# Will this change to a Trainium2 kernel pass its check?

The kernel runs 3 model parts in a row (gpt2xl, stablelm, starcoder3) on the 8 cores of one Trainium2 chip. It is written with Tile and Bass and kept as a source tree under src/, which a build step joins into one file. The check builds it, runs it in the instruction-level simulator with the race detector on, and compares the outputs with a reference. The source before the change passes.

## The change

~~~diff
--- a/src/common/exchange.py
+++ b/src/common/exchange.py
@@ -26,7 +26,7 @@
                               dma_engine_mask=peer.peer_dma_mask)
             else:
                 cc.wait_entry_barrier(synchronizes=[out])
-                cc.wait_inc(sem, sum(p.peer_dma_mask.bit_count() for p in peers), acquire=[out])
+                cc.wait_inc(sem, sum(p.peer_dma_mask.bit_count() for p in peers), acquire=[out[1:8]])
         m.nc.sync.dma_start(out[0], src)
 def opened(m, outs, sems):
     return m.tc.collective(replica_groups=CHIP, sems=sems, shared_outs=outs)
--- a/src/gpt2xl/exchanges.py
+++ b/src/gpt2xl/exchanges.py
@@ -5,7 +5,7 @@
         hi = lo + 16 * (blocks[1] - blocks[0])
         x.scatter(m.mixown[lo:hi, :, :], m.mix[half][:, blocks[0]:blocks[1], :], "R (S a) i f -> S (i a) R f")
 def gather_h2(m, x):
-    for dst, src in zip(m.h2T, (m.h2own[:, 0, 0:c.CUT], m.h2own[:, 0, c.CUT:], m.h2own[:, 1])):
+    for dst, src in zip(m.h2T, (m.h2own[:, 1, 0:c.CUT], m.h2own[:, 1, c.CUT:], m.h2own[:, 0])):
         x.gather(dst.rearrange("p r k t -> p r (k t)"), src.rearrange("p k t -> p (k t)"), "R p f -> S p R f")
 def scatter_part(m, x, b):
     x.scatter(m.recv[b], m.part[b % 2], "R (S a) n -> S (R a) n")
--- a/src/gpt2xl/plan.py
+++ b/src/gpt2xl/plan.py
@@ -3,9 +3,9 @@
 def place(m):
     p = m.arena.place
     m.hT = [p(f"hT{h}", "D", h * 9984, [128, c.KT, c.HALF]) for h in range(2)]
-    tiles = ((0, c.CUT), (5376, c.KT - c.CUT), (9984, c.KT))
+    tiles = ((9984, c.CUT), (15360, c.KT - c.CUT), (0, c.KT))
     m.h2T = [p(f"h2T{i}", "D", at, [128, 8, n, 48]) for i, (at, n) in enumerate(tiles)]
-    m.recv = [p(f"recv{b}", "D", b * 3200, [128, c.D]) for b in range(c.BLOCKS)]
+    m.recv = [p(f"recv{b}", "D", at, [128, c.D]) for b, at in enumerate((9984, 13184, 0, 3200, 6400, 9600))]
     m.wqk = [p(f"wqk{i}", "E", 3328 * i, [128, c.KT, 128]) for i in range(3)]
     m.wv = p("wv", "E", 9984, [128, c.KT, 192])
     m.w24 = p("w24", "E", 14976, [128, c.KT, 192])
--- a/src/gpt2xl/up.py
+++ b/src/gpt2xl/up.py
@@ -2,7 +2,7 @@
 from src.gpt2xl import config as c
 ACT = mybir.ActivationFunctionType
 def tokens(m, half, k):
-    if half:
+    if not half:
         return m.h2T[2][:, :, k, :]
     return m.h2T[0][:, :, k, :] if k < c.CUT else m.h2T[1][:, :, k - c.CUT, :]
 def leave(m, s, half, f, bank, read):
@@ -13,12 +13,12 @@
     mark = m.act.tick(m.nc.scalar.activation(dst, src, ACT.Gelu_apprx_tanh, bias=m.cols1[:, 56 + f:57 + f]))
     bank.freed = (mark,)
     s.last(m.act, bank.f32, hid, m.cols1)
-def run(m, s, half, banks, after_first=None):
-    for group in ((0, 1, 2, 3), (4, 5, 6)) if not half else [(f,) for f in range(c.FT)]:
+def run(m, s, half, banks, groups, after_first=None):
+    for group in groups:
         marks = {}
         for ks in (range(c.CUT), range(c.CUT, c.KT)):
             for f in group:
-                bank = banks[(c.FT * half + f) % len(banks)]
+                bank = banks[f % len(banks)]
                 w = m.wup[:, :, 128 * f:128 * f + 128] if f < 6 else m.wup6
                 if not ks[0]:
                     m.pe.wait(*bank.freed)
@@ -26,10 +26,10 @@
                     inst = m.nc.tensor.matmul(bank.f32[:, 0:c.HALF], w[:, k, :], tokens(m, half, k), start=k == 0, stop=k == c.KT - 1)
                 marks[f] = m.pe.tick(inst)
                 s.last(m.pe, bank.f32, m.wup if f < 6 else m.wup6)
-            s.last(m.pe, *(m.h2T[2:] if half else m.h2T[0:1 + (ks[0] > 0)]))
+            s.last(m.pe, *(m.h2T[0:1 + (ks[0] > 0)] if half else m.h2T[2:]))
             if after_first and ks[0]:
                 after_first(marks[group[0]])
                 after_first = None
         for f in group:
-            leave(m, s, half, f, banks[(c.FT * half + f) % len(banks)], marks[f])
+            leave(m, s, half, f, banks[f % len(banks)], marks[f])
 
--- a/src/schedule.py
+++ b/src/schedule.py
@@ -59,11 +59,9 @@
     def loads_of_the_next(mark):
         weights(m, s, [(m.wd2, "stablelm_w_down")], mark)
         hidden2.up_weights(m, s)
-        keys3.load(m, s, m.V3, "v_past")
-    with section(m, "up0") as s:
-        up.run(m, s, 0, m.bank[0:4], loads_of_the_next)
+        down2.load_selectors(m, s)
     with section(m, "up1") as s:
-        up.run(m, s, 1, m.bank[0:4])
+        up.run(m, s, 1, m.bank[0:4], ((0, 1, 2, 3), (4, 5, 6)), loads_of_the_next)
 def block(m, x, b, banks, before=None):
     with section(m, f"down{b}") as s:
         if before:
@@ -72,81 +70,90 @@
     exchanges.scatter_part(m, x, b)
 def gpt2xl_down(m, x):
     low, high = m.bank[0:4], m.bank[4:8]
-    block(m, x, 0, high, lambda s: project3.load(m, s))
-    block(m, x, 1, low, lambda s: down2.load_selectors(m, s))
-    block(m, x, 2, high)
-    centred = {}
-    def sums(s):
+    block(m, x, 0, high)
+    block(m, x, 1, low)
+    with section(m, "up0") as s:
+        up.run(m, s, 0, high, [(f,) for f in range(4)])
         mark = finish.run(m, s, (0, 1), low, c2.STATS, enter2.statistics(m, s))
-        centred[0] = enter2.centre(m, s, mark)
-    block(m, x, 3, low, sums)
-    with section(m, "turn2") as s:
-        enter2.turn(m, s, centred[0], m.bank[0])
+        centred = enter2.centre(m, s, mark)
+        up.run(m, s, 0, high, [(f,) for f in range(4, 7)])
+        enter2.turn(m, s, centred, low[0])
     enter2.gather(m, x)
     exchanges.send_y0(m, x)
-    block(m, x, 4, high, lambda s: project3.key_value_weights(m, s))
-    block(m, x, 5, low)
 def ahead(m, x):
+    low, high = m.bank[0:4], m.bank[4:8]
+    block(m, x, 5, high)
+    block(m, x, 2, low, lambda s: project3.load(m, s))
     with section(m, "ahead") as s:
+        ready = ahead2.hidden(m, s, m.bank[4:7])
+        first = ahead2.down(m, s, 0, (m.bank[7], m.bank[0]), ready)
+        second = ahead2.down(m, s, 1, m.bank[1:3], ready)
+        first(s)
+    enter3.gather_parts(m, x, 0)
+    with section(m, "ahead_b") as s:
+        second(s)
+    enter3.gather_parts(m, x, 1)
+    block(m, x, 3, high, lambda s: enter3.selectors(m, s))
+    block(m, x, 4, low)
+    m.todo.add(hidden2.units(m, m.bank[5:8]) + down2.units(m, (m.bank[7], m.bank[5], m.bank[6])))
+def starcoder3_enter(m, x):
+    with section(m, "rows3") as s:
+        mark = enter3.sums(m, s, m.bank[4])
         weights(m, s, [(m.wo3, "starcoder3_w_o")])
+        m.todo.fill(s)
+        mark = enter3.spread(m, s, mark, m.bank[0])
+        m.todo.fill(s)
+        mark = enter3.centre(m, s, mark, m.bank[0])
+        h3 = enter3.turn(m, s, mark, m.bank[1])
         wide = lambda name: m.ins["starcoder3_" + name][None, :].partition_broadcast(24)
         m.stream.load(s, m.b3w, [(m.b3w[:, a:a + n], wide(name)) for a, name, n in ((0, "b_q", 384), (384, "b_k", 32), (416, "b_v", 32))])
-        ready = ahead2.hidden(m, s, m.bank[4:7])
-        ahead2.down(m, s, 0, (m.bank[7], m.bank[0]), ready)
-    enter3.gather_parts(m, x, 0)
-    with section(m, "ahead_b") as s:
-        ahead2.down(m, s, 1, m.bank[1:3], ready)
-    enter3.gather_parts(m, x, 1)
-    m.todo.add(hidden2.units(m, m.bank[5:8]) + down2.units(m, (m.bank[7], m.bank[5], m.bank[6])))
+        project3.run(m, s, h3, m.bank[2])
+def starcoder3_wait(m, x):
+    project3.scatter(m, x)
+    down2.scatter_a(m, x)
     with section(m, "finish_b") as s:
+        m.todo.fill(s, 2)
+        finish.run(m, s, (2, 3, 4, 5), m.bank[0:4], c1.CHUNKS)
         m.todo.fill(s, 3)
-        finish.run(m, s, (2, 3, 4, 5), m.bank[0:4], c1.CHUNKS)
-        enter3.selectors(m, s)
-        m.todo.fill(s, 4)
-def starcoder3_enter(m, x):
-    down2.scatter_a(m, x)
     exchanges.gather_rest(m, x)
-    with section(m, "rows3") as s:
-        mark = enter3.sums(m, s, m.bank[4])
-        enter3.own_columns(m, s, mark)
+    exchanges.store_y0(m)
+    with section(m, "own3") as s:
+        enter3.own_columns(m, s)
         m.stream.load(s, m.bo3w, [(m.bo3w, m.ins["starcoder3_b_o"][None, :].partition_broadcast(24))])
-        m.todo.fill(s)
-        mark = enter3.centre(m, s, enter3.spread(m, s, mark, m.bank[0]), m.bank[0])
-        m.todo.fill(s)
-        project3.run(m, s, enter3.turn(m, s, mark, m.bank[1]), m.bank[2])
-    project3.scatter(m, x)
-    exchanges.store_y0(m)
-    with section(m, "wait3") as s:
-        m.todo.fill(s, 6)
-        m.todo.flush(s)
-    assert not m.todo.units
-    for n in range(2):
-        down2.scatter_b(m, x, n)
+        m.todo.fill(s, 3)
 def starcoder3_attend(m, x):
     past, new = m.bank[1:3], m.bank[3]
     with section(m, "scores3") as s:
+        turned = rotary3.key(m, s)
+        views, marks = scores3.past_scores(m, s, rotary3.query(m, s, m.bank[0]), past)
+        m.todo.fill(s)
+        new_mark = scores3.new_scores(m, s, rotary3.key_columns(m, s, m.bank[4], turned), new)
+        m.todo.flush(s)
         m.act.tick(m.nc.scalar.activation(m.warm, m.minus_half, mybir.ActivationFunctionType.Exp))
         s.last(m.act, m.warm, m.minus_half)
-        turned = rotary3.key(m, s)
-        views, marks = scores3.past_scores(m, s, rotary3.query(m, s, m.bank[0]), past)
-        new_mark = scores3.new_scores(m, s, rotary3.key_columns(m, s, m.bank[4], turned), new)
-        m.sp.wait(new_mark)
+        keys3.load(m, s, m.V3, "v_past", new_mark)
     exchanges.store_rest(m)
     with section(m, "values3") as s:
         mark = scores3.minus_max(m, s, views, marks, new_mark, new, past, m.bank[0])
+        m.todo.fill(s)
         marks = scores3.exponentials(m, s, views, mark, new, past)
-        values3.run(m, s, marks, m.bank[4], m.bank[5])
+        m.todo.fill(s, 3)
+        values3.run(m, s, marks, m.bank[4], m.bank[0])
+        m.todo.flush(s)
     values3.gather(m, x)
-    with section(m, "finish2") as s:
-        down2.finish(m, s, m.bank[0])
+    for n in range(2):
+        down2.scatter_b(m, x, n)
+    with section(m, "warm3") as s:
         warm.keep(m, s, m.bank[7], 8)
-    down2.send(m, x)
 def starcoder3_leave(m, x):
     with section(m, "output3") as s:
         output3.run(m, s, m.bank[6])
     output3.gather(m, x)
+    with section(m, "finish2") as s:
+        down2.finish(m, s, m.bank[0])
+    down2.send(m, x)
+    output3.store(m)
     down2.store(m)
-    output3.store(m)
 def phase(m, sems, outs, *stages):
     with exchange.opened(m, outs, sems) as cc:
         x = exchange.Phase(m, cc)
@@ -163,6 +170,7 @@
     phase(m, 5, [m.mixown, m.K24, m.V24], gpt2xl_attention)
     phase(m, 3, m.h2T, gpt2xl_middle)
     gpt2xl_up(m)
-    phase(m, 13, [*m.recv, m.h1T, m.y0all, m.p16, m.p8], gpt2xl_down, ahead)
-    phase(m, 12, [m.recvA, m.recvB, m.q72, m.kn, m.vn, m.mixall, m.y0rest, m.y1a, m.y1b, m.y2], starcoder3_enter, starcoder3_attend, starcoder3_leave)
+    phase(m, 5, [*m.recv[0:2], m.h1T, m.y0all], gpt2xl_down)
+    phase(m, 8, [*m.recv[2:6], m.p16, m.p8], ahead, starcoder3_enter)
+    phase(m, 12, [m.recvA, m.recvB, m.q72, m.kn, m.vn, m.mixall, m.y0rest, m.y1a, m.y1b, m.y2], starcoder3_wait, starcoder3_attend, starcoder3_leave)
 
--- a/src/stablelm/ahead.py
+++ b/src/stablelm/ahead.py
@@ -34,6 +34,8 @@
     chains = [[(m.hidA[0:c.frows(f), f, :], m.wd2[0:c.frows(f), f, a:a + 512], 0) for f in range(c.FT)] + residual(m, slice(0, 64), a)
               for a in (1024 * n, 1024 * n + 512)]
     outs, mark = gemm.beside(m, s, c.NA, 512, banks, chains, ready[0], later={3: ready[1]})
-    for g, line in enumerate((m.dve, m.act)):
-        flip.copied(m, s, line, m.partA[n][:, 512 * g:512 * g + 512], outs[g], mark, banks[g])
+    def follow(s):
+        for g, line in enumerate((m.dve, m.act)):
+            flip.copied(m, s, line, m.partA[n][:, 512 * g:512 * g + 512], outs[g], mark, banks[g])
+    return follow
 
--- a/src/stablelm/enter.py
+++ b/src/stablelm/enter.py
@@ -24,10 +24,10 @@
     mark = m.pe.tick(inst)
     s.last(m.pe, m.xhatl, m.ident, bank.f32)
     gain, bias = (m.cols2[:, a:a + 16].unsqueeze(2).to_broadcast([128, 16, 16]) for a in (0, 16))
-    m.dve.wait(mark)
     for j in range(2):
         part = ps.rearrange("p (k j a) -> p j k a", k=16, j=2)[:, j]
-        tmp = m.gained[:, j, :].rearrange("p (k a) -> p k a", k=16)
+        tmp = m.gained.rearrange("p (k a) -> p k a", k=16)
+        m.dve.wait(mark)
         mark = m.dve.tick(nc.vector.tensor_tensor(tmp, part, gain, ALU.mult))
         m.dve.wait(mark)
         mark = m.dve.tick(nc.vector.tensor_tensor(m.h1own[j], tmp, bias, ALU.add))
--- a/src/stablelm/plan.py
+++ b/src/stablelm/plan.py
@@ -7,14 +7,14 @@
     m.wgu = p("wgu", "C", 40960, [128, c.KT, 128])
     m.wd2 = p("wd2", "A", 0, [128, c.FT, c.D])
     m.sel = p("sel", "G", 14976, [96, c.NA + c.NB])
-    m.xhatl = p("xhatl", "D", 2048, [96, c.D])
-    m.gained = p("gained", "D", 0, [128, 2, 256], F32)
+    m.xhatl = p("xhatl", "E", 8192, [96, c.D])
+    m.gained = p("gained", "E", 12288, [128, 256], F32)
     m.h1own = [p(f"h1own{j}", "G", 13952 + 512 * j, [128, c.KT, 16]) for j in range(2)]
-    m.h1T = p("h1T", "F", 11136, [128, 16, 256])
-    m.siluA = p("siluA", "F", 3072, [128, c.FT, c.NA], F32)
+    m.h1T = p("h1T", "E", 0, [128, 16, 256])
+    m.siluA = p("siluA", "F", 11136, [128, c.FT, c.NA], F32)
     m.hidA = p("hidA", "B", 41504, [128, c.FT, c.NA])
     m.partA = [p(f"partA{n}", "F", 2048 * n, [64, c.D // 2]) for n in range(2)]
-    m.recvA = p("recvA", "F", 4736, [64, c.D])
+    m.recvA = p("recvA", "F", 12672, [64, c.D])
     m.hid2 = p("hid2", "G", 0, [128, c.FT, c.NB])
     m.silu = [p(f"silu{i}", "G", 1536 + 512 * i, [128, c.NB], F32) for i in range(2)]
     m.part2 = [p(f"part2{n}", "B", 2048 * n, [128, 1024]) for n in range(2)]
--- a/src/starcoder3/enter.py
+++ b/src/starcoder3/enter.py
@@ -7,10 +7,10 @@
     x.gather(m.p16[:, 1024 * n:1024 * n + 1024], m.partA[n][1:33:2, :], "R p n -> S (R p) n")
     x.gather(m.p8[64 * n:64 * n + 64, :], m.partA[n][33:49:2, :], "R p n -> S (R p) n")
 def selectors(m, s):
-    src = m.ident.rearrange("p (g t) -> p g t", g=4).unsqueeze(2).to_broadcast([128, 4, 4, 32])
-    mark = m.dve.tick(m.nc.vector.tensor_copy(m.spread.rearrange("p g (h t) -> p g h t", h=4), src))
-    s.last(m.dve, m.spread, m.ident)
-    return mark
+    for n, to in enumerate(m.spread):
+        src = m.ident[:, 64 * n:64 * n + 64].rearrange("p (g t) -> p g t", g=2).unsqueeze(2).to_broadcast([128, 2, 4, 32])
+        m.dve.tick(m.nc.vector.tensor_copy(to.rearrange("p g (h t) -> p g h t", h=4), src))
+    s.last(m.dve, *m.spread, m.ident)
 def sums(m, s, bank):
     m.pe.wait(*bank.freed)
     for g in range(4):
@@ -37,9 +37,9 @@
     at = 0
     for g, n in enumerate((2, 2, 1, 1)):
         out, src = bank.f32[:, at:at + 6 * n].rearrange("p (i n) -> p i n", n=6), m.st3.unsqueeze(1).to_broadcast([128, n, 6])
-        inst, at = m.nc.tensor.matmul(out, m.spread[:, g, :], src, start=not g, stop=False, skip_group_check=True), at + 6 * n
+        inst, at = m.nc.tensor.matmul(out, m.spread[g // 2][:, g % 2, :], src, start=not g, stop=False, skip_group_check=True), at + 6 * n
     mark = m.pe.tick(inst)
-    s.last(m.pe, m.spread, m.st3, bank.f32)
+    s.last(m.pe, *m.spread, m.st3, bank.f32)
     return mark
 def centre(m, s, mark, bank):
     m.dve.wait(mark)
@@ -48,8 +48,8 @@
     s.last(m.dve, m.mv3, bank.f32)
     root, _ = norm.scales(m, s, m.mv3, c.EPS, mark, bias=False)
     return norm.centred(m, s, m.dve, m.xhat3, m.x3, m.mv3, root)
-def own_columns(m, s, ready):
-    whole = m.stream.load(s, m.x3w, [(m.x3w[:, 512 * g:512 * g + 512], m.x3[c.tokens(g % 4), :]) for g in range(6)], ready, reads=(m.x3,))
+def own_columns(m, s):
+    whole = m.stream.load(s, m.x3w, [(m.x3w[:, 512 * g:512 * g + 512], m.x3[c.tokens(g % 4), :]) for g in range(6)], reads=(m.x3,))
     m.stream.load(s, m.x3own, [(m.x3own, m.x3w[:, bass.ds(m.pid * 384, 384)])], whole, reads=(m.x3w,))
 def turn(m, s, ready, bank):
     nc = m.nc
--- a/src/starcoder3/plan.py
+++ b/src/starcoder3/plan.py
@@ -6,10 +6,10 @@
     m.Kn = p("Kn", "E", 0, [128, c.PAIRS, c.NJ, 128])
     m.V3 = p("V3", "E", 0, [128, c.PAIRS, c.NJ, 128])
     m.w3 = p("w3", "B", 0, [128, c.KT, 448])
-    m.w3s = p("w3s", "F", 0, [128, 2, c.KT, 32])
+    m.w3s = p("w3s", "E", 13312, [128, 2, c.KT, 32])
     m.b3w = p("b3w", "B", 42272, [24, 448])
-    m.p16 = p("p16", "D", 0, [128, c.DIN])
-    m.p8 = p("p8", "D", 4096, [128, c.DIN // 2])
+    m.p16 = p("p16", "D", 12800, [128, c.DIN])
+    m.p8 = p("p8", "D", 16896, [128, c.DIN // 2])
     m.wo3 = p("wo3", "B", 21504, [128, c.KT, 384])
     m.gb3 = p("gb3", "K", 1408, [128, 12, 4])
     m.stage3 = p("stage3", "H", 1024, [12, 512])
@@ -19,41 +19,41 @@
 def enter(m, p):
     m.x3w = m.nc.dram_tensor("x3w", [c.T, c.D], BF16)[:, :]
     m.arena.whole[m.x3w.tensor.name] = m.x3w
+    m.x3 = p("x3", "D", 12800, [128, 512])
+    m.xhat3 = p("xhat3", "D", 13824, [128, 512])
+    m.gained3 = p("gained3", "D", 14848, [128, c.KT, 24], F32)
+    m.h3T = p("h3T", "D", 17152, [128, c.KT, 24])
+    m.spread = [p("spread0", "G", 13952, [128, 2, 128], F32), p("spread1", "D", 18944, [128, 2, 128], F32)]
+    m.st3 = p("st3", "K", 1952, [128, 6], F32)
+    m.mv3 = p("mv3", "K", 2272, [128, 4], F32)
+    m.q3 = p("q3", "B", 0, [24, 448], F32)
+    m.q3low = p("q3low", "B", 1792, [24, 448], F32)
+def attention(m, p):
+    m.q72 = p("q72", "F", 16768, [72, 128], F32)
+    m.kn = p("kn", "F", 17280, [3, 256], F32)
+    m.vn = p("vn", "F", 18304, [3, 256], F32)
+    m.mixall = p("mixall", "B", 39936, [128, 8, 72])
+    m.y2 = p("y2", "E", 0, [24, 8, 384])
+    m.y3low = p("y3low", "H", 3712, [24, 384], F32)
     m.y3 = p("y3", "D", 0, [24, 384])
     m.x3own = p("x3own", "D", 1024, [24, 384])
-    m.gained3 = p("gained3", "D", 4096, [128, c.KT, 24], F32)
-    m.x3 = p("x3", "D", 16640, [128, 512])
-    m.xhat3 = p("xhat3", "D", 17664, [128, 512])
-    m.spread = p("spread", "D", 10496, [128, 4, 128], F32)
-    m.st3 = p("st3", "K", 1952, [128, 6], F32)
-    m.mv3 = p("mv3", "K", 2272, [128, 4], F32)
-    m.h3T = p("h3T", "B", 39936, [128, c.KT, 24])
-    m.q3 = p("q3", "D", 8192, [24, 448], F32)
-    m.q3low = p("q3low", "H", 3712, [24, 448], F32)
-def attention(m, p):
-    m.y2 = p("y2", "E", 0, [24, 8, 384])
-    m.y3low = p("y3low", "H", 3712, [24, 384], F32)
-    m.mixc = p("mixc", "D", 18432, [128, 24, 24])
-    m.q72 = p("q72", "H", 0, [72, 128], F32)
-    m.kn = p("kn", "H", 512, [3, 256], F32)
-    m.vn = p("vn", "H", 1536, [3, 256], F32)
-    m.mixall = p("mixall", "H", 2560, [128, 8, 72])
-    m.vnb = p("vnb", "D", 12544, [3, 256])
-    m.turn = [p(f"turn{i}", "D", 13056 + 512 * i, [72, 128], F32) for i in range(2)]
+    m.turn = [p(f"turn{i}", "D", 6912 + 512 * i, [72, 128], F32) for i in range(2)]
     m.turn += [p(f"turn{i}", "D", i * 1024, [3, 256], F32) for i in (2, 3)]
-    m.qr = p("qr", "D", 14080, [72, 128])
-    m.kr = p("kr", "D", 14336, [3, 256])
-    m.qT3 = p("qT3", "D", 14848, [128, 72])
-    m.kT3 = p("kT3", "D", 15008, [128, 2, 3])
-    m.mx3 = [p(f"mx3{i}", "D", 15040 + 160 * i, [128, 72]) for i in range(3)]
-    m.snb = p("snb", "D", 15520, [3, 72])
-    m.diag = p("diag", "D", 15680, [72, 72])
-    m.neg72 = p("neg72", "D", 15840, [72, 1], F32)
-    m.bo3w = p("bo3w", "D", 15872, [24, 384])
-    m.P3 = p("P3", "D", 6400, [128, c.NJ, c.NS])
-    m.pnew = p("pnew", "D", 8000, [3, 72])
-    m.mixT3 = p("mixT3", "D", 9984, [128, 72])
-    m.rs = p("rs", "D", 10144, [128, 72], F32)
+    m.P3 = p("P3", "D", 4096, [128, c.NJ, c.NS])
+    m.pnew = p("pnew", "D", 5696, [3, 72])
+    m.mixT3 = p("mixT3", "D", 5856, [128, 72])
+    m.rs = p("rs", "D", 6016, [128, 72], F32)
+    m.vnb = p("vnb", "D", 6400, [3, 256])
+    m.qr = p("qr", "D", 7936, [72, 128])
+    m.kr = p("kr", "D", 9984, [3, 256])
+    m.qT3 = p("qT3", "D", 10496, [128, 72])
+    m.kT3 = p("kT3", "D", 10656, [128, 2, 3])
+    m.mx3 = [p(f"mx3{i}", "D", 10688 + 160 * i, [128, 72]) for i in range(3)]
+    m.snb = p("snb", "D", 11168, [3, 72])
+    m.diag = p("diag", "D", 11328, [72, 72])
+    m.neg72 = p("neg72", "D", 11488, [72, 1], F32)
+    m.bo3w = p("bo3w", "D", 11520, [24, 384])
+    m.mixc = p("mixc", "D", 14848, [128, 24, 24])
     m.cosb = p("cosb", "K", 3040, [72, 64])
     m.sinb = p("sinb", "K", 3168, [72, 64])
     m.ss = p("ss", "K", 3296, [72, 2, 64], F32)
--- a/src/starcoder3/project.py
+++ b/src/starcoder3/project.py
@@ -2,11 +2,12 @@
 from src.starcoder3 import config as c
 def load(m, s):
     short = [m.ins["starcoder3_" + n].rearrange("(g p j) n -> p g (j n)", g=6, j=4) for n in ("w_k", "w_v")]
-    m.stream.load(s, m.w3s, [(m.w3s[:, i].rearrange("p (g j) n -> p g (j n)", j=4), w) for i, w in enumerate(short)])
+    ready = m.stream.load(s, m.w3s, [(m.w3s[:, i].rearrange("p (g j) n -> p g (j n)", j=4), w) for i, w in enumerate(short)])
     w_q = m.ins["starcoder3_w_q"].rearrange("(g p j) n -> p g j n", g=6, j=4)
     m.stream.load(s, m.w3, [(m.w3[:, 4 * g:4 * g + 4, 0:384], w_q[:, g]) for g in range(6)])
-def key_value_weights(m, s):
-    m.pool.settle()
+    key_value_weights(m, s, ready)
+def key_value_weights(m, s, ready):
+    m.pool.wait(ready)
     for i in range(2):
         m.pool.tick(m.nc.gpsimd.tensor_copy(m.w3[:, :, 384 + 32 * i:416 + 32 * i], m.w3s[:, i]))
     s.last(m.pool, m.w3, m.w3s)
~~~

## Review

The change moves tiles in regions B, D, E, F, G and H, splits one phase into two, narrows an acquire to out[1:8], and reorders sections. The first question is how src/schedule.py orders the stages and sections before the change.

~~~text
$ cat -n src/schedule.py | sed -n '80,159p'
80	        mark = finish.run(m, s, (0, 1), low, c2.STATS, enter2.statistics(m, s))
81	        centred[0] = enter2.centre(m, s, mark)
82	    block(m, x, 3, low, sums)
83	    with section(m, "turn2") as s:
84	        enter2.turn(m, s, centred[0], m.bank[0])
85	    enter2.gather(m, x)
86	    exchanges.send_y0(m, x)
87	    block(m, x, 4, high, lambda s: project3.key_value_weights(m, s))
88	    block(m, x, 5, low)
89	def ahead(m, x):
90	    with section(m, "ahead") as s:
91	        weights(m, s, [(m.wo3, "starcoder3_w_o")])
92	        wide = lambda name: m.ins["starcoder3_" + name][None, :].partition_broadcast(24)
93	        m.stream.load(s, m.b3w, [(m.b3w[:, a:a + n], wide(name)) for a, name, n in ((0, "b_q", 384), (384, "b_k", 32), (416, "b_v", 32))])
94	        ready = ahead2.hidden(m, s, m.bank[4:7])
95	        ahead2.down(m, s, 0, (m.bank[7], m.bank[0]), ready)
96	    enter3.gather_parts(m, x, 0)
97	    with section(m, "ahead_b") as s:
98	        ahead2.down(m, s, 1, m.bank[1:3], ready)
99	    enter3.gather_parts(m, x, 1)
100	    m.todo.add(hidden2.units(m, m.bank[5:8]) + down2.units(m, (m.bank[7], m.bank[5], m.bank[6])))
101	    with section(m, "finish_b") as s:
102	        m.todo.fill(s, 3)
103	        finish.run(m, s, (2, 3, 4, 5), m.bank[0:4], c1.CHUNKS)
104	        enter3.selectors(m, s)
105	        m.todo.fill(s, 4)
106	def starcoder3_enter(m, x):
107	    down2.scatter_a(m, x)
108	    exchanges.gather_rest(m, x)
109	    with section(m, "rows3") as s:
110	        mark = enter3.sums(m, s, m.bank[4])
111	        enter3.own_columns(m, s, mark)
112	        m.stream.load(s, m.bo3w, [(m.bo3w, m.ins["starcoder3_b_o"][None, :].partition_broadcast(24))])
113	        m.todo.fill(s)
114	        mark = enter3.centre(m, s, enter3.spread(m, s, mark, m.bank[0]), m.bank[0])
115	        m.todo.fill(s)
116	        project3.run(m, s, enter3.turn(m, s, mark, m.bank[1]), m.bank[2])
117	    project3.scatter(m, x)
118	    exchanges.store_y0(m)
119	    with section(m, "wait3") as s:
120	        m.todo.fill(s, 6)
121	        m.todo.flush(s)
122	    assert not m.todo.units
123	    for n in range(2):
124	        down2.scatter_b(m, x, n)
125	def starcoder3_attend(m, x):
126	    past, new = m.bank[1:3], m.bank[3]
127	    with section(m, "scores3") as s:
128	        m.act.tick(m.nc.scalar.activation(m.warm, m.minus_half, mybir.ActivationFunctionType.Exp))
129	        s.last(m.act, m.warm, m.minus_half)
130	        turned = rotary3.key(m, s)
131	        views, marks = scores3.past_scores(m, s, rotary3.query(m, s, m.bank[0]), past)
132	        new_mark = scores3.new_scores(m, s, rotary3.key_columns(m, s, m.bank[4], turned), new)
133	        m.sp.wait(new_mark)
134	    exchanges.store_rest(m)
135	    with section(m, "values3") as s:
136	        mark = scores3.minus_max(m, s, views, marks, new_mark, new, past, m.bank[0])
137	        marks = scores3.exponentials(m, s, views, mark, new, past)
138	        values3.run(m, s, marks, m.bank[4], m.bank[5])
139	    values3.gather(m, x)
140	    with section(m, "finish2") as s:
141	        down2.finish(m, s, m.bank[0])
142	        warm.keep(m, s, m.bank[7], 8)
143	    down2.send(m, x)
144	def starcoder3_leave(m, x):
145	    with section(m, "output3") as s:
146	        output3.run(m, s, m.bank[6])
147	    output3.gather(m, x)
148	    down2.store(m)
149	    output3.store(m)
150	def phase(m, sems, outs, *stages):
151	    with exchange.opened(m, outs, sems) as cc:
152	        x = exchange.Phase(m, cc)
153	        for stage in stages:
154	            stage(m, x)
155	        assert x.used == sems, x.used
156	def run(m):
157	    prologue(m)
158	    front.run(m)
159	    with section(m, "vectors") as s:
~~~

The next question: where are the section, the settle, tick and wait helpers and the stream defined?

~~~text
$ grep -rnE '^(class|def|    def) ' src/common
src/common/flip.py:4:def transposes(m, s, src, tiles, banks, split, *ready):
src/common/flip.py:21:def scaled(m, s, flipped, dst, gains, biases, *free, first=None):
src/common/flip.py:37:def copied(m, s, line, dst, ps, mark, bank, *free):
src/common/norm.py:4:def stats(m, s, src, chunks, st, mv, ready, again=0):
src/common/norm.py:10:def aggregate(m, s, st, mv, n, mark, again=0):
src/common/norm.py:18:def scales(m, s, mv, eps, mark, bias=True):
src/common/norm.py:30:def centred(m, s, line, out, src, mv, *ready):
src/common/warm.py:1:def keep(m, s, bank, n, *ready):
src/common/backlog.py:2:class Backlog:
src/common/backlog.py:3:    def __init__(self):
src/common/backlog.py:5:    def add(self, units):
src/common/backlog.py:7:    def fill(self, s, n=1):
src/common/backlog.py:12:    def flush(self, s):
src/common/arena.py:16:class Bank:
src/common/arena.py:17:    def __init__(self, nc, n):
src/common/arena.py:21:class Arena:
src/common/arena.py:22:    def __init__(self, nc):
src/common/arena.py:28:    def place(self, name, zone, at, shape, dtype=BF16):
src/common/gemm.py:2:def chain(m, s, out, bank, pairs, *ready, later=None):
src/common/gemm.py:12:def _listed(m, s, banks, pairs):
src/common/gemm.py:18:def twins(m, s, rows, cols, bank, pairs, *ready, later=None):
src/common/gemm.py:28:def beside(m, s, rows, cols, banks, chains, *ready, later=None):
src/common/gemm.py:41:def summed(m, s, out, low, high, tmp, mark, bank):
src/common/lines.py:2:class Line:
src/common/lines.py:3:    def __init__(self, m, name, engine, step=1):
src/common/lines.py:6:    def tick(self, inst):
src/common/lines.py:10:    def wait(self, *marks):
src/common/lines.py:16:    def mark(self):
src/common/lines.py:18:    def settle(self):
src/common/lines.py:20:class Section:
src/common/lines.py:21:    def __init__(self, m, serial):
src/common/lines.py:23:    def last(self, line, *tensors):
src/common/lines.py:27:    def fill(self, done):
src/common/lines.py:35:def section(m, name):
src/common/lines.py:43:def make(m):
src/common/stream.py:3:class Stream:
src/common/stream.py:4:    def __init__(self, m):
src/common/stream.py:8:    def load(self, s, dst, parts, *after, reads=(), by=None):
src/common/stream.py:18:def tiled(dst, src):
src/common/tables.py:3:def place(m):
(53 lines in all)
~~~

The grep showed the helpers. The hazards are that h1T, w3s and V3 share E and that p16, p8 and x3 share D, together with the wait counts of the marks. How do Section and Line order tiles?

~~~text
$ cat -n src/common/lines.py | sed -n '1,70p'
1	from contextlib import contextmanager
2	class Line:
3	    def __init__(self, m, name, engine, step=1):
4	        self.name, self.e, self.sem, self.step = name, engine, m.tc.alloc_semaphore("line_" + name), step
5	        self.n, self.seen, self.part = 0, {}, None
6	    def tick(self, inst):
7	        inst.then_inc(self.sem, self.step)
8	        self.n += self.step
9	        return self, self.n, self.part
10	    def wait(self, *marks):
11	        for mark in marks:
12	            if mark is None or mark[2] != self.part or self.seen.get(mark[0].name, 0) >= mark[1]:
13	                continue
14	            self.seen[mark[0].name] = mark[1]
15	            self.e.wait_ge(mark[0].sem, mark[1])
16	    def mark(self):
17	        return self, self.n, self.part
18	    def settle(self):
19	        self.wait(self.mark())
20	class Section:
21	    def __init__(self, m, serial):
22	        self.m, self.ends, self.serial = m, {}, serial
23	    def last(self, line, *tensors):
24	        for t in tensors:
25	            name = t.tensor.name
26	            self.ends.setdefault(name, [self.m.arena.whole[name], {}])[1][line.name] = (line, line.n)
27	    def fill(self, done):
28	        for t, by in self.ends.values():
29	            for line, n in by.values():
30	                done.setdefault((line.sem, n), []).append(t)
31	        for line in self.m.lines:
32	            if line.n:
33	                done.setdefault((line.sem, line.n), [])
34	@contextmanager
35	def section(m, name):
36	    done, s = {}, Section(m, m.sections)
37	    m.sections += 1
38	    for line in m.lines:
39	        line.n, line.seen, line.part = 0, {}, s.serial
40	    with m.tc.tile_critical(name=name, done=done):
41	        yield s
42	        s.fill(done)
43	def make(m):
44	    nc = m.nc
45	    m.sections = 0
46	    m.pe, m.act, m.dve, m.pool, m.sp = (
47	        Line(m, n, e) for n, e in (("pe", nc.tensor), ("act", nc.scalar), ("dve", nc.vector), ("pool", nc.gpsimd), ("sp", nc.sync)))
48	    m.lines = [m.pe, m.act, m.dve, m.pool, m.sp]
~~~

lines.py answers: inside a section order comes from manual marks, and s.last publishes ends to Tile across sections. The stream carries the weight loads that the change moves into other sections. On which engine do these loads wait, and what do after and reads order?

~~~text
$ cat -n src/common/stream.py | sed -n '1,40p'
1	from src.common.lines import Line
2	RING = 8
3	class Stream:
4	    def __init__(self, m):
5	        self.m, self.n = m, 0
6	        self.slots = [Line(m, f"load{i}", None, step=16) for i in range(RING)]
7	        m.lines += self.slots
8	    def load(self, s, dst, parts, *after, reads=(), by=None):
9	        slot, line = self.slots[self.n % RING], by or self.m.sp
10	        self.n += 1
11	        if slot.n:
12	            line.wait(slot.mark())
13	        line.wait(*after)
14	        for to, src in parts:
15	            mark = slot.tick(line.e.dma_start(to, src))
16	        s.last(slot, dst, *reads)
17	        return mark
18	def tiled(dst, src):
19	    n, rest = divmod(src.shape[0], 128)
20	    parts = [(dst[:, 0:n, :], src[0:n * 128, :].rearrange("(k p) n -> p k n", p=128))]
21	    return parts + ([(dst[0:rest, n, :], src[n * 128:, :])] if rest else [])
~~~

The backlog decides which units run at each fill and what flush does. Does flush run every remaining unit, or only deferred tails?

~~~text
$ cat -n src/common/backlog.py | sed -n '1,30p'
1	from collections import deque
2	class Backlog:
3	    def __init__(self):
4	        self.units, self.late = deque(), None
5	    def add(self, units):
6	        self.units += units
7	    def fill(self, s, n=1):
8	        for _ in range(min(n, len(self.units))):
9	            follow = self.units.popleft()(s)
10	            self.flush(s)
11	            self.late = follow
12	    def flush(self, s):
13	        if self.late:
14	            self.late(s)
15	        self.late = None
~~~

backlog.py shows flush runs just one pending tail. The hidden units read h1T, which the change places under V3 in E. How many units are there, and which marks tie their h1T reads to later work?

~~~text
$ cat -n src/stablelm/hidden.py | sed -n '1,60p'
1	from functools import partial
2	from concourse import mybir
3	from src.common import gemm
4	from src.common.stream import tiled
5	from src.stablelm import config as c
6	ACT = mybir.ActivationFunctionType
7	ALU = mybir.AluOpType
8	def gate_weights(m, s):
9	    m.stream.load(s, m.wg, tiled(m.wg, m.ins["stablelm_w_gate"][:, 0:640]))
10	def up_weights(m, s):
11	    g, u = m.ins["stablelm_w_gate"], m.ins["stablelm_w_up"]
12	    m.stream.load(s, m.wu, tiled(m.wu, u[:, 0:640]))
13	    m.stream.load(s, m.wgu, tiled(m.wgu[:, :, 0:64], g[:, 640:704]) + tiled(m.wgu[:, :, 64:128], u[:, 640:704]))
14	def units(m, banks):
15	    chains = [(f, up) for f in range(c.FT) for up in (False, True)][:2 * c.FT - 1]
16	    return [partial(chain, m, f, up, banks[n % len(banks)]) for n, (f, up) in enumerate(chains)]
17	def chain(m, f, up, bank, s):
18	    w, cols = (m.wgu, slice(0, 128)) if f == 5 else (m.wu if up else m.wg, slice(128 * f, 128 * f + 128))
19	    ps, tmp, r = bank.f32[:, 0:c.NB], m.silu[f % 2], c.frows(f)
20	    mark = gemm.chain(m, s, ps, bank, [(w[:, k, cols], m.h1T[:, 4:12, 16 * k:16 * k + 16]) for k in range(c.KT)])
21	    def follow(s):
22	        if not up:
23	            m.act.wait(mark, *m.silu_free[f % 2])
24	            m.silu_ready[f % 2] = m.act.tick(m.nc.scalar.activation(tmp[0:r, :], ps[0:r, :], ACT.Silu))
25	            bank.freed = (m.silu_ready[f % 2],)
26	            s.last(m.act, bank.f32, tmp)
27	        if up or f == 5:
28	            m.dve.wait(mark, m.silu_ready[f % 2])
29	            for here, there in ((slice(0, 64), slice(64, 128)), (slice(64, 128), slice(0, 64))):
30	                inst = m.nc.vector.tensor_tensor(m.hid2[0:r, f, there], tmp[0:r, here], ps[128 - r:128, here], ALU.mult)
31	            d = m.dve.tick(inst)
32	            bank.freed, m.silu_free[f % 2] = (d,), (d,)
33	            s.last(m.dve, bank.f32, tmp, m.hid2)
34	    return follow
~~~

hidden.py lines 14-16 give the h1T units. The change moves the b3w load into rows3, ahead of project3.run, and keeps no mark of it, as line 93 kept none before. Does project3.run read b3w there, and what does it wait on?

~~~text
$ cat -n src/starcoder3/project.py | sed -n '1,45p'
1	from src.common import gemm
2	from src.starcoder3 import config as c
3	def load(m, s):
4	    short = [m.ins["starcoder3_" + n].rearrange("(g p j) n -> p g (j n)", g=6, j=4) for n in ("w_k", "w_v")]
5	    m.stream.load(s, m.w3s, [(m.w3s[:, i].rearrange("p (g j) n -> p g (j n)", j=4), w) for i, w in enumerate(short)])
6	    w_q = m.ins["starcoder3_w_q"].rearrange("(g p j) n -> p g j n", g=6, j=4)
7	    m.stream.load(s, m.w3, [(m.w3[:, 4 * g:4 * g + 4, 0:384], w_q[:, g]) for g in range(6)])
8	def key_value_weights(m, s):
9	    m.pool.settle()
10	    for i in range(2):
11	        m.pool.tick(m.nc.gpsimd.tensor_copy(m.w3[:, :, 384 + 32 * i:416 + 32 * i], m.w3s[:, i]))
12	    s.last(m.pool, m.w3, m.w3s)
13	def run(m, s, ready, bank):
14	    pairs = [(m.ident[0:24, 0:24], m.b3w)] + [(m.h3T[:, k, :], m.w3[:, k, :]) for k in range(c.KT)]
15	    (low, high), mark = gemm.twins(m, s, 24, 448, bank, pairs, ready[0], later={9: ready[1], 17: ready[2]})
16	    gemm.summed(m, s, m.q3, low, high, m.q3low, mark, bank)
17	def scatter(m, x):
18	    x.scatter(m.q72, m.q3[:, 0:384].rearrange("t (h e) -> t h e", h=3), "R (S t) h e -> S (R t h) e")
19	    x.scatter(m.kn, m.q3[:, 384:416], "R (S t) n -> S t (R n)")
20	    x.scatter(m.vn, m.q3[:, 416:448], "R (S t) n -> S t (R n)")
~~~

rows3 also holds sums, spread, centre and turn, most of whose D tiles now lie over p16 and p8. Which marks order the p16 and p8 reads before x3, xhat3, gained3 and h3T are written?

~~~text
$ cat -n src/starcoder3/enter.py | sed -n '9,75p'
9	def selectors(m, s):
10	    src = m.ident.rearrange("p (g t) -> p g t", g=4).unsqueeze(2).to_broadcast([128, 4, 4, 32])
11	    mark = m.dve.tick(m.nc.vector.tensor_copy(m.spread.rearrange("p g (h t) -> p g h t", h=4), src))
12	    s.last(m.dve, m.spread, m.ident)
13	    return mark
14	def sums(m, s, bank):
15	    m.pe.wait(*bank.freed)
16	    for g in range(4):
17	        m.nc.tensor.matmul(bank.f32[c.quadrant(g), :], rows_of(m, 0, 32), m.p16[:, 512 * g:512 * g + 512], start=True, stop=False,
18	                           tile_position=(0, 32 * g))
19	    for g in range(4):
20	        half, a = slice(g // 2 * 64, g // 2 * 64 + 64), g % 2 * 512
21	        inst = m.nc.tensor.matmul(bank.f32[c.quadrant(g), :], m.pick8[half, 0:32], m.p8[half, a:a + 512], start=False, stop=True,
22	                                  tile_position=(g // 2 * 64, 32 * g))
23	    mark = m.pe.tick(inst)
24	    s.last(m.pe, m.p16, m.p8, m.pick, m.pick8, bank.f32)
25	    m.act.wait(mark)
26	    a = m.act.tick(m.nc.scalar.copy(m.x3[64:128, :], bank.f32[64:128, :]))
27	    m.dve.wait(mark)
28	    d = m.dve.tick(m.nc.vector.tensor_copy(m.x3[0:64, :], bank.f32[0:64, :]))
29	    bank.freed = (a, d)
30	    m.dve.wait(a, d)
31	    mark = m.dve.tick(m.nc.vector.bn_stats(m.st3, m.x3))
32	    s.last(m.act, m.x3, bank.f32)
33	    s.last(m.dve, m.x3, m.st3, bank.f32)
34	    return mark
35	def spread(m, s, mark, bank):
36	    m.pe.wait(mark, *bank.freed)
37	    at = 0
38	    for g, n in enumerate((2, 2, 1, 1)):
39	        out, src = bank.f32[:, at:at + 6 * n].rearrange("p (i n) -> p i n", n=6), m.st3.unsqueeze(1).to_broadcast([128, n, 6])
40	        inst, at = m.nc.tensor.matmul(out, m.spread[:, g, :], src, start=not g, stop=False, skip_group_check=True), at + 6 * n
41	    mark = m.pe.tick(inst)
42	    s.last(m.pe, m.spread, m.st3, bank.f32)
43	    return mark
44	def centre(m, s, mark, bank):
45	    m.dve.wait(mark)
46	    mark = m.dve.tick(m.nc.vector.bn_aggr(m.mv3[:, 0:2], bank.f32[:, 0:36].rearrange("p (i n) -> p i n", n=6)))
47	    bank.freed = (mark,)
48	    s.last(m.dve, m.mv3, bank.f32)
49	    root, _ = norm.scales(m, s, m.mv3, c.EPS, mark, bias=False)
50	    return norm.centred(m, s, m.dve, m.xhat3, m.x3, m.mv3, root)
51	def own_columns(m, s, ready):
52	    whole = m.stream.load(s, m.x3w, [(m.x3w[:, 512 * g:512 * g + 512], m.x3[c.tokens(g % 4), :]) for g in range(6)], ready, reads=(m.x3,))
53	    m.stream.load(s, m.x3own, [(m.x3own, m.x3w[:, bass.ds(m.pid * 384, 384)])], whole, reads=(m.x3w,))
54	def turn(m, s, ready, bank):
55	    nc = m.nc
56	    xhat = m.xhat3.rearrange("t (p j) -> t j p", j=4)
57	    m.pe.wait(ready, *bank.freed)
58	    for j in range(4):
59	        inst = nc.tensor.transpose(bank.bf16[:, 128 * j:128 * j + 128], xhat[:, j, :], m.ident)
60	    m.dve.wait(m.pe.tick(inst))
61	    s.last(m.pe, m.xhat3, m.ident, bank.f32)
62	    ps = bank.bf16[:, 0:512].rearrange("p (j g t) -> p g j t", j=4, g=4)
63	    marks = []
64	    for g in (0, 2, 4):
65	        gain, bias = (m.gb3[:, v + g:v + g + 2, :].unsqueeze(3).to_broadcast([128, 2, 4, c.T]) for v in (0, 6))
66	        wide = lambda t: t[:, 4 * g:4 * g + 8, :].rearrange("p (g j) t -> p g j t", j=4)
67	        mark = m.dve.tick(nc.vector.tensor_tensor(wide(m.gained3), ps[:, g % 4:g % 4 + 2, :, 0:c.T], gain, ALU.mult))
68	        m.dve.wait(mark)
69	        marks.append(m.dve.tick(nc.vector.tensor_tensor(wide(m.h3T), wide(m.gained3), bias, ALU.add)))
70	    bank.freed = (mark,)
71	    s.last(m.dve, bank.f32, m.gained3, m.h3T, m.gb3)
72	    return marks
~~~

project.py lines 14-15 read b3w on the PE, while the new rows3 loads b3w without keeping its mark. Which page tells whether accesses inside a tile_critical are ordered by Tile?

~~~text
$ grep -rnE tile_critical docs
(library or docs, not printed)
~~~

gemm.twins may add waits of its own. Does twins wait on any mark besides ready, bank.freed and later before the b3w matmul is issued?

~~~text
$ cat -n src/common/gemm.py | sed -n '1,48p'
1	from concourse import mybir
2	def chain(m, s, out, bank, pairs, *ready, later=None):
3	    m.pe.wait(*ready, *bank.freed)
4	    n = len(pairs)
5	    for k, (lhsT, rhs, *at) in enumerate(pairs):
6	        m.pe.wait(*(later or {}).get(k, ()))
7	        to = out[:, at[0]:at[0] + rhs.shape[-1]] if at else out
8	        inst = m.nc.tensor.matmul(to, lhsT, rhs, start=k == 0, stop=k == n - 1)
9	    mark = m.pe.tick(inst)
10	    _listed(m, s, [bank], pairs)
11	    return mark
12	def _listed(m, s, banks, pairs):
13	    seen = set()
14	    for t in (*(bank.f32 for bank in banks), *(t for pair in pairs for t in pair[:2])):
15	        if t.tensor.name not in seen:
16	            seen.add(t.tensor.name)
17	            s.last(m.pe, t)
18	def twins(m, s, rows, cols, bank, pairs, *ready, later=None):
19	    parts = [bank.f32[a:a + rows, 0:cols] for a in (0, 64)]
20	    m.pe.wait(*ready, *bank.freed)
21	    n = len(pairs)
22	    for k, (lhsT, rhs) in enumerate(pairs):
23	        m.pe.wait((later or {}).get(k))
24	        inst = m.nc.tensor.matmul(parts[k % 2], lhsT, rhs, start=k < 2, stop=k >= n - 2, tile_position=(0, 64 * (k % 2)))
25	    mark = m.pe.tick(inst)
26	    _listed(m, s, [bank], pairs)
27	    return parts, mark
28	def beside(m, s, rows, cols, banks, chains, *ready, later=None):
29	    outs = [bank.f32[a:a + rows, 0:cols] for bank, a in zip(banks, (0, 64))]
30	    m.pe.wait(*ready, *banks[0].freed, *banks[1].freed)
31	    for k in range(max(map(len, chains))):
32	        m.pe.wait((later or {}).get(k))
33	        for g in range(2):
34	            for lhsT, rhs, *at in chains[g][k:k + 1]:
35	                a = at[0] if at else 0
36	                inst = m.nc.tensor.matmul(outs[g][:, a:a + rhs.shape[-1]], lhsT, rhs, start=k == 0, stop=k == len(chains[g]) - 1,
37	                                          tile_position=(lhsT.start_partition(), 64 * g))
38	    mark = m.pe.tick(inst)
39	    _listed(m, s, banks, [*chains[0], *chains[1]])
40	    return outs, mark
41	def summed(m, s, out, low, high, tmp, mark, bank):
42	    m.act.wait(mark)
43	    a = m.act.tick(m.nc.scalar.copy(tmp, low))
44	    m.dve.wait(a)
45	    d = m.dve.tick(m.nc.vector.tensor_tensor(out, tmp, high, mybir.AluOpType.add))
46	    bank.freed = (a, d)
47	    s.last(m.act, tmp, bank.f32)
48	    s.last(m.dve, out, tmp, bank.f32)
~~~

The V3 load waits on new_mark. On which engine does new_scores tick new_mark?

~~~text
$ cat -n src/starcoder3/scores.py | sed -n '1,64p'
1	from concourse import mybir
2	from src.starcoder3 import config as c
3	ACT = mybir.ActivationFunctionType
4	ALU = mybir.AluOpType
5	AX = mybir.AxisListType
6	SPLIT = (7, 4)
7	def past_scores(m, s, ready, past):
8	    marks, views = [], []
9	    m.pe.wait(ready)
10	    for i, n in enumerate(SPLIT):
11	        view = past[i].f32[:, 0:72 * n].rearrange("p (j n) -> p j n", n=72)
12	        m.pe.wait(*past[i].freed)
13	        for j in range(n):
14	            for a in range(c.PAIRS):
15	                inst = m.nc.tensor.matmul(view[:, j, 12 * a:12 * a + 12], m.KT3[:, a, 7 * i + j, :], m.qT3[:, 12 * a:12 * a + 12],
16	                                          start=j == 0 and a == 0, stop=False, skip_group_check=True)
17	        marks.append(m.pe.tick(inst))
18	        views.append(view)
19	    s.last(m.pe, m.KT3, m.qT3, *(b.f32 for b in past))
20	    return views, marks
21	def new_scores(m, s, ready, new):
22	    nc = m.nc
23	    m.pe.wait(ready, *new.freed)
24	    for g in range(2):
25	        nc.tensor.matmul(new.f32[0:3, 36 * g:36 * g + 36], m.kT3[:, g, :], m.qT3[:, 36 * g:36 * g + 36], start=not g, stop=False,
26	                         skip_group_check=True)
27	    mark = m.pe.tick(nc.tensor.matmul(new.f32[0:3, 0:72], m.ident[0:3, 0:3], m.mask3.rearrange("p g t h -> p (g t h)"),
28	                                      start=False, stop=False, skip_group_check=True))
29	    s.last(m.pe, m.qT3, m.kT3, m.ident, m.mask3, new.f32)
30	    return mark
31	def minus_max(m, s, views, marks, new_mark, new, past, turn):
32	    nc, v = m.nc, m.nc.vector
33	    m.act.wait(new_mark)
34	    snb = m.act.tick(nc.scalar.copy(m.snb, new.f32[0:3, 0:72]))
35	    s.last(m.act, m.snb, new.f32)
36	    for i in range(2):
37	        m.dve.wait(marks[i])
38	        mark = m.dve.tick(v.tensor_reduce(m.mx3[i], views[i].rearrange("p j n -> p n j"), AX.X, ALU.max))
39	    m.dve.wait(mark)
40	    mark = m.dve.tick(v.tensor_tensor(m.mx3[2], m.mx3[0], m.mx3[1], ALU.max))
41	    m.pe.wait(snb, mark, *turn.freed)
42	    nc.tensor.transpose(turn.bf16[0:72, 0:128], m.mx3[2], m.ident)
43	    m.dve.wait(m.pe.tick(nc.tensor.transpose(turn.bf16[0:72, 128:131], m.snb, m.ident[0:3, 0:3])))
44	    mark = m.dve.tick(v.tensor_reduce(m.neg72, turn.bf16[0:72, 0:131], AX.X, ALU.max, negate=True))
45	    turn.freed = (mark,)
46	    m.dve.wait(mark)
47	    mark = m.dve.tick(v.tensor_scalar(m.diag, m.ident[0:72, 0:72], m.neg72, None, ALU.mult))
48	    s.last(m.pe, m.mx3[2], m.snb, m.ident, turn.f32)
49	    s.last(m.dve, m.neg72, m.diag, m.ident, turn.f32, *m.mx3, *(b.f32 for b in past))
50	    return mark
51	def exponentials(m, s, views, mark, new, past):
52	    nc, out = m.nc, []
53	    m.pe.wait(mark)
54	    for i, n in enumerate(SPLIT):
55	        m.act.wait(m.pe.tick(nc.tensor.matmul(views[i], m.ones[0:72, :], m.diag.unsqueeze(1).to_broadcast([72, n, 72]),
56	                                              start=False, stop=True, skip_group_check=True)))
57	        out.append(m.act.tick(nc.scalar.activation(m.P3[:, 7 * i:7 * i + n, :], views[i], ACT.Exp, scale=c.SCALE)))
58	        past[i].freed = (out[-1],)
59	    ps = new.f32[0:3, 0:72]
60	    m.act.wait(m.pe.tick(nc.tensor.matmul(ps, m.ones[0:72, 0:3], m.diag, start=False, stop=True, skip_group_check=True)))
61	    out.append(m.act.tick(nc.scalar.activation(m.pnew, ps, ACT.Exp, scale=c.SCALE)))
62	    new.freed = (out[-1],)
63	    s.last(m.pe, m.ones, m.diag, new.f32, *(b.f32 for b in past))
64	    s.last(m.act, m.P3, m.pnew, new.f32, *(b.f32 for b in past))
~~~

The grep pointed to lines 118-140 of docs/trainium-docs/programming-models/02-tile.md; gemm.twins adds no other wait (lines 20-24), and new_mark is a PE tick after unit 10. What exactly does a critical section order between its own instructions and its DMAs?

~~~text
$ cat -n docs/trainium-docs/programming-models/02-tile.md | sed -n '114,152p'
(library or docs, not printed)
~~~

The Tile page says that the instructions of a critical section's body get no waits from Tile against each other. The class of report stays a judgement between a race and an unwritten read. The remaining question for the check: does the b3w read in rows3, which has no wait on its load, surface as a race?

## Verdict

1. The change moves the b3w load from section ahead into rows3, where project3.run reads b3w. The mark that stream.load returns is kept neither before nor after the change.
2. Before: schedule.py line 93 loaded b3w in ahead and line 116 read it in rows3. Stream.load calls s.last (stream.py line 16), so Tile ordered the two sections.
3. Now: the first matmul of project3.run reads b3w (project.py lines 14-15). gemm.twins waits on ready[0], bank.freed and later (gemm.py lines 20-23), all marks from turn or the bank. By the Tile page, the instructions of one section's body get no waits from Tile against each other, so nothing orders the load before the read.
4. Closed: w3s to w3, by pool.wait(ready). V3 over h1T: unit 10 precedes new_scores on the PE, and new_mark is a PE tick (scores.py line 27). x3 over p16: the waits on the PE mark (enter.py lines 23-28).
5. Open: the entry barriers, the narrowed acquire and the entry order of sections, weighed as likely sound.
6. The b3w load weighs most. A late load could instead show as a bad read; an unordered read and write is likely reported as a data race.

Forecast: data race.

## The check

~~~text
tile_stack_gpt2xl_stablelm_starcoder3.py: 46 modules, 1811 lines
E   concourse.bass_interp.WorkerRaceCondition: Worker process crashed during simulation: 1 (exit code 1), 2 (exit code 1), 3 (exit code 1), 4 (exit code 1), 5 (exit code 1), 6 (exit code 1), 7 (exit code 1), 8 (exit code 1)
E   Worker 1 raised bass_rust.RaceCondition: Single-core race (core 0)
E   READ(timed_kernel/b3w_221) without proper synchronization with prior op WRITE(timed_kernel/b3w_221) that updates line_load7 to 96, but this READ only waited on line_load7 >= 80. The prior op is SDMA packets on HWDGE queue of SP (qSPDynamicHW) engines 0,1,2,3,4,5,6,7,8,9,10,11 (#82 on engine 0).
E   Prior Instruction I-3094 :  SP DMACopy wait:S[line_load7]>=80 out=[dt.bfloat16@timed_kernel/b3w_221_set:[[448, 24], [1, 384]]] in=[dt.bfloat16@starcoder3_b_q_set:[[0, 24], [1, 384]]] queue=qSPDynamicHW mode=Copy oob_is_err=True cce_op=AluOpType.bypass single_packet=False ant_dge_precooked=True  update:S[line_load7]+=16 layer=timed_kernel
E   Current Instruction I-3098 :  PE Matmult wait:S[line_dve]>=174 out=[dt.float32@bank2_set:[[512, 24], [1, 448]]] in=[dt.bfloat16@timed_kernel/b3w_221_set:[[448, 24], [1, 448]], dt.bfloat16@timed_kernel/ident_94_set:[[128, 24], [1, 24]]] start_tensor_calc=True stop_tensor_calc=False tile_size=(32, 32) tile_position=(0, 0)  layer=timed_kernel
E   Prior WRITE AP: PhysicalAccessPattern(ap=[[448, 24], [1, 384]], offset=0, dtype=dt.bfloat16, dynamic_ap_info=None, memref='timed_kernel/b3w_221', memsetref='timed_kernel/b3w_221_set', shape_register=None, bass_ap=None)
E   Current READ AP: PhysicalAccessPattern(ap=[[448, 24], [1, 448]], offset=0, dtype=dt.bfloat16, dynamic_ap_info=None, memref='timed_kernel/b3w_221', memsetref='timed_kernel/b3w_221_set', shape_register=None, bass_ap=None)
E   Shadow view of prior WRITE:1792
E   Shadow view of current READ:1896
E   Prior Instruction Traceback:
E     File "test_sim_stack_gpt2xl_stablelm_starcoder3.py", line 1161, in test_tile_stack_gpt2xl_stablelm_starcoder3
E       _rtest()
E     File "test_sim_stack_gpt2xl_stablelm_starcoder3.py", line 867, in test_tile_stack_gpt2xl_stablelm_starcoder3
E       _ret = tile_stack_gpt2xl_stablelm_starcoder3_kernel(tc, ins, outs)
E     File "src/main.py:30, in tile_stack_gpt2xl_stablelm_starcoder3_kernel
E       schedule__run(m)
E     File "src/schedule.py:174, in schedule__run
E       schedule__phase(m, 8, [*m.recv[2:6], m.p16, m.p8], schedule__ahead, schedule__starcoder3_enter)
E     File "src/schedule.py:161, in schedule__phase
E       stage(m, x)
E     File "src/schedule.py:109, in schedule__starcoder3_enter
E       m.stream.load(s, m.b3w, [(m.b3w[:, a:a + n], wide(name)) for a, name, n in ((0, "b_q", 384), (384, "b_k", 32), (416, "b_v", 32))])
E     File "src/common/stream.py:15, in load
E       mark = slot.tick(line.e.dma_start(to, src))
E   Current Instruction Traceback:
E     File "test_sim_stack_gpt2xl_stablelm_starcoder3.py", line 1161, in test_tile_stack_gpt2xl_stablelm_starcoder3
E       _rtest()
E     File "test_sim_stack_gpt2xl_stablelm_starcoder3.py", line 867, in test_tile_stack_gpt2xl_stablelm_starcoder3
E       _ret = tile_stack_gpt2xl_stablelm_starcoder3_kernel(tc, ins, outs)
E     File "src/main.py:30, in tile_stack_gpt2xl_stablelm_starcoder3_kernel
E       schedule__run(m)
E     File "src/schedule.py:174, in schedule__run
E       schedule__phase(m, 8, [*m.recv[2:6], m.p16, m.p8], schedule__ahead, schedule__starcoder3_enter)
E     File "src/schedule.py:161, in schedule__phase
E       stage(m, x)
E     File "src/schedule.py:110, in schedule__starcoder3_enter
E       starcoder3_project__run(m, s, h3, m.bank[2])
E     File "src/starcoder3/project.py:16, in starcoder3_project__run
E       (low, high), mark = common_gemm__twins(m, s, 24, 448, bank, pairs, ready[0], later={9: ready[1], 17: ready[2]})
E     File "src/common/gemm.py:24, in common_gemm__twins
E       inst = m.nc.tensor.matmul(parts[k % 2], lhsT, rhs, start=k < 2, stop=k >= n - 2, tile_position=(0, 64 * (k % 2)))
E   caused by RuntimeError: in instruction I-3098: OpDebugInfo(OpDebugInfoData { op_name: None, tensorizer_id: None, filename: Some("tile_stack_gpt2xl_stablelm_starcoder3.py"), lineno: Some(431), bass_funcname: Some("common_gemm__twins"), kernel_name: Some("test_tile_stack_gpt2xl_stablelm_starcoder3:timed_kernel"), 
E   (The other workers' errors are in this exception's `raised`, and on stderr.)
1 failed
~~~

## Finding the cause

The run names I-3094, the b3w DMA (update of line_load7 to 96), against I-3098, the PE matmul waiting on line_dve >= 174, as a race within rows3. What is the exact text around the load in the changed src/schedule.py, and which earlier section can hold it?

~~~text
$ cat -n src/schedule.py | sed -n '70,125p'
70	    exchanges.scatter_part(m, x, b)
71	def gpt2xl_down(m, x):
72	    low, high = m.bank[0:4], m.bank[4:8]
73	    block(m, x, 0, high)
74	    block(m, x, 1, low)
75	    with section(m, "up0") as s:
76	        up.run(m, s, 0, high, [(f,) for f in range(4)])
77	        mark = finish.run(m, s, (0, 1), low, c2.STATS, enter2.statistics(m, s))
78	        centred = enter2.centre(m, s, mark)
79	        up.run(m, s, 0, high, [(f,) for f in range(4, 7)])
80	        enter2.turn(m, s, centred, low[0])
81	    enter2.gather(m, x)
82	    exchanges.send_y0(m, x)
83	def ahead(m, x):
84	    low, high = m.bank[0:4], m.bank[4:8]
85	    block(m, x, 5, high)
86	    block(m, x, 2, low, lambda s: project3.load(m, s))
87	    with section(m, "ahead") as s:
88	        ready = ahead2.hidden(m, s, m.bank[4:7])
89	        first = ahead2.down(m, s, 0, (m.bank[7], m.bank[0]), ready)
90	        second = ahead2.down(m, s, 1, m.bank[1:3], ready)
91	        first(s)
92	    enter3.gather_parts(m, x, 0)
93	    with section(m, "ahead_b") as s:
94	        second(s)
95	    enter3.gather_parts(m, x, 1)
96	    block(m, x, 3, high, lambda s: enter3.selectors(m, s))
97	    block(m, x, 4, low)
98	    m.todo.add(hidden2.units(m, m.bank[5:8]) + down2.units(m, (m.bank[7], m.bank[5], m.bank[6])))
99	def starcoder3_enter(m, x):
100	    with section(m, "rows3") as s:
101	        mark = enter3.sums(m, s, m.bank[4])
102	        weights(m, s, [(m.wo3, "starcoder3_w_o")])
103	        m.todo.fill(s)
104	        mark = enter3.spread(m, s, mark, m.bank[0])
105	        m.todo.fill(s)
106	        mark = enter3.centre(m, s, mark, m.bank[0])
107	        h3 = enter3.turn(m, s, mark, m.bank[1])
108	        wide = lambda name: m.ins["starcoder3_" + name][None, :].partition_broadcast(24)
109	        m.stream.load(s, m.b3w, [(m.b3w[:, a:a + n], wide(name)) for a, name, n in ((0, "b_q", 384), (384, "b_k", 32), (416, "b_v", 32))])
110	        project3.run(m, s, h3, m.bank[2])
111	def starcoder3_wait(m, x):
112	    project3.scatter(m, x)
113	    down2.scatter_a(m, x)
114	    with section(m, "finish_b") as s:
115	        m.todo.fill(s, 2)
116	        finish.run(m, s, (2, 3, 4, 5), m.bank[0:4], c1.CHUNKS)
117	        m.todo.fill(s, 3)
118	    exchanges.gather_rest(m, x)
119	    exchanges.store_y0(m)
120	    with section(m, "own3") as s:
121	        enter3.own_columns(m, s)
122	        m.stream.load(s, m.bo3w, [(m.bo3w, m.ins["starcoder3_b_o"][None, :].partition_broadcast(24))])
123	        m.todo.fill(s, 3)
124	def starcoder3_attend(m, x):
125	    past, new = m.bank[1:3], m.bank[3]
~~~

Moving the load earlier requires that the bytes of b3w, from B 42272, are free of hidA, whose size depends on the sizes in the stablelm configuration. Which values do FT and NA have?

~~~text
$ grep -rnE '(FT|NA|NB|CUT|KT|FF|BLOCKS)\b.*=|return|def ' src/stablelm/config.py
2:NA, NB = 64, 128
3:KT = 16
4:FF = 704
5:FT = 6
9:def frows(f):
10:    return min(128, FF - 128 * f)
~~~

The listing gives the sizes for hidA: FT is 6 and NA is 64. The hid half of blocks 0 and 1 has not been looked at. Which half does place give to each block in the gpt2xl configuration, and is it half 1 for blocks 0 and 1?

~~~text
$ grep -rnE . src/gpt2xl/config.py
1:T, D, HD, SLOTS = 768, 1600, 64, 3
2:BLOCKS, HALF = 6, 384
3:KT = 13
4:OWN = 16
5:EPS = 1e-5
6:FF = 800
7:FT = 7
8:CHUNKS = [(n * 400, 400) for n in range(4)]
9:OCHUNKS = [(0, 448), (448, 448), (896, 448), (1344, 256)]
10:ROWS = 96
11:CUT = 7
12:def place(b):
13:    return (b - 2) % 6
14:def krows(k):
15:    return min(128, D - 128 * k)
16:def frows(f):
17:    return min(128, FF - 128 * f)
~~~

The lines answer it: rows3 at lines 100-110 loads b3w and reads it in one section; place gives blocks 0, 1 and 5 half 1, so that point closes. hidA takes 6 * 64 * 2 = 768 bytes from 41504 and ends at 42272, where b3w starts. Does moving the load to section ahead order it?

The detector names a WRITE of b3w by the SP DMA I-3094, which raises line_load7 to 96, and a READ of b3w by the PE matmul I-3098, which waits on line_dve >= 174 and had seen line_load7 at 80 at most. The change moved the load from section ahead to line 109 of src/schedule.py, inside rows3, directly before project3.run at line 110. The first pair in project3.run (project.py line 15) reads b3w, and gemm.twins gets the marks from turn; the mark of the load is dropped. Between two instructions of one section's body Tile adds no wait. Before the change the load and the read lay in two sections, and s.last in stream.py line 16 let Tile order them.

~~~diff
--- a/src/schedule.py
+++ b/src/schedule.py
@@ -85,6 +85,8 @@
     block(m, x, 5, high)
     block(m, x, 2, low, lambda s: project3.load(m, s))
     with section(m, "ahead") as s:
+        wide = lambda name: m.ins["starcoder3_" + name][None, :].partition_broadcast(24)
+        m.stream.load(s, m.b3w, [(m.b3w[:, a:a + n], wide(name)) for a, name, n in ((0, "b_q", 384), (384, "b_k", 32), (416, "b_v", 32))])
         ready = ahead2.hidden(m, s, m.bank[4:7])
         first = ahead2.down(m, s, 0, (m.bank[7], m.bank[0]), ready)
         second = ahead2.down(m, s, 1, m.bank[1:3], ready)
@@ -105,8 +107,6 @@
         m.todo.fill(s)
         mark = enter3.centre(m, s, mark, m.bank[0])
         h3 = enter3.turn(m, s, mark, m.bank[1])
-        wide = lambda name: m.ins["starcoder3_" + name][None, :].partition_broadcast(24)
-        m.stream.load(s, m.b3w, [(m.b3w[:, a:a + n], wide(name)) for a, name, n in ((0, "b_q", 384), (384, "b_k", 32), (416, "b_v", 32))])
         project3.run(m, s, h3, m.bank[2])
 def starcoder3_wait(m, x):
     project3.scatter(m, x)
~~~

The b3w load lies in section ahead and its read in rows3, so Tile likely adds the wait and the race on b3w goes. The kernel likely passes; a further fault that this race hid is possible, most likely another unordered access among the moved tiles.

~~~text
tile_stack_gpt2xl_stablelm_starcoder3.py: 46 modules, 1811 lines
Relative error of output 0 in the simulator: 3.959e-03
Relative error of output 1 in the simulator: 5.808e-03
Relative error of output 2 in the simulator: 6.412e-03
1 passed
~~~

The fix was run again with one part left out at a time (lines of the changed kernel):
- src/schedule.py:88: needed; without it: E   concourse.bass_interp.WorkerFailure: Worker process crashed during simulation: 1 (exit code 1), 2 (exit code 1), 3 (exit code 1), 4 (exit code 1), 5 (exit code 1), 6 (exit code 1), 7 (exit code 1)
- src/schedule.py:108: needed; without it: E   concourse.bass_interp.WorkerRaceCondition: Worker process crashed during simulation: 1 (exit code 1), 2 (exit code 1), 3 (exit code 1), 4 (exit code 1), 5 (exit code 1), 6 (exit code 1), 7 (exit c

## Why

The change moved the b3w load from section ahead into rows3, just before project3.run, whose first matmul reads b3w. The mark of the load was kept in neither version. By docs/trainium-docs/programming-models/02-tile.md, Tile puts no waits between the instructions of one tile_critical body, and each section here is such a body (lines.py line 40). The detector named that pair: the SP DMA I-3094 raises line_load7 to 96, and the PE matmul I-3098 reads b3w having waited on line_load7 only to 80. With the load back in ahead and nothing else altered, the check passed. Leaving out its removal from rows3 brought a WorkerRaceCondition again, though the shortened message names no tile. In these runs, loading b3w in rows3 and reading it there without the load's mark raced, while loading it in ahead and reading it in rows3 held.

Read before the verdict: src/schedule.py:80-159, src/common/lines.py:1-70, src/common/stream.py:1-40, src/common/backlog.py:1-30, src/stablelm/hidden.py:1-60, src/starcoder3/project.py:1-45, src/starcoder3/enter.py:9-75, src/common/gemm.py:1-48, src/starcoder3/scores.py:1-64, docs/trainium-docs/programming-models/02-tile.md:114-152.
